# Will this change to a Trainium2 kernel pass its check?

The kernel runs 3 model parts in a row (unet, mamba780, pythia1b) on the 8 cores of one Trainium2 chip. It is written with Tile and Bass and kept as a source tree under src/, which a build step joins into one file. The check builds it, runs it in the instruction-level simulator with the race detector on, and compares the outputs with a reference. The source before the change passes.

## The change

~~~diff
--- a/src/common/stream.py
+++ b/src/common/stream.py
@@ -2,11 +2,12 @@
 TURN = 48
 def ring(k, i):
     return k.sem(f"w{i % RING}")
-def issue(k, first, loads):
+def issue(k, first, loads, queue=None):
+    queue = queue or k.sp
     for i, parts in enumerate(loads, first):
         assert len(parts) == 3
         if i >= RING:
-            k.sp.wait_ge(ring(k, i), TURN * (i // RING))
+            queue.wait_ge(ring(k, i), TURN * (i // RING))
         for dst, src in parts:
-            k.sp.dma_start(out=dst, in_=src).then_inc(ring(k, i), 16)
+            queue.dma_start(out=dst, in_=src).then_inc(ring(k, i), 16)
 
--- a/src/mamba/output.py
+++ b/src/mamba/output.py
@@ -1,7 +1,7 @@
 from src.common.kernel import ACT, ALU, AXIS, BF
 from src.common.stream import RING, TURN, ring
 from src.mamba.config import EPS, INNER, LAST
-from src.mamba.plan import L_O
+from src.unet.plan import L_WO
 def residual_rows(k, bank_a, bank_b):
     s, pe, a = k.sb, k.pe, k.act
     wide, fold, eye, x = bank_a[:].bitcast(BF), bank_b[:].bitcast(BF), s["eye_bf"], s["xrow"]
@@ -34,7 +34,7 @@
     k.pool.tensor_tensor(out, out, k.sb["neghalf"][0 : out.shape[0], 0 : out.shape[1]], ALU.pow).then_inc(pool, 1)
 def partial24(k, bank):
     s, pe, a, p = k.sb, k.pe, k.act, k.pool
-    pe.wait_ge(ring(k, L_O), TURN * (L_O // RING + 1))
+    pe.wait_ge(ring(k, L_WO), TURN * (L_WO // RING + 1))
     pe.wait_ge(k.sem("mg.t"), 1)
     for m in range(3):
         for n in range(3):
--- a/src/mamba/plan.py
+++ b/src/mamba/plan.py
@@ -29,8 +29,8 @@
     ("rs", (P, 3), F32), ("rs24", (24, 1), F32), ("pickx", (P, 80), F32)])
 PLAN += pack("UG", 12288, [("pb2", (P, CH), BF)])
 FIRST = UNET_LOADS
-L_Z, L_ZX, L_U, L_UX, L_BC, L_BCX, L_KP, L_O = range(FIRST, FIRST + 8)
-LOADS = FIRST + 8
+L_Z, L_ZX, L_U, L_UX, L_BC, L_BCX, L_KP = range(FIRST, FIRST + 7)
+LOADS = FIRST + 7
 def _rows(dst, src):
     by = src.rearrange("(r q) n -> r q n", q=160)
     return [(dst[:, 0:8], src.rearrange("(r q) n -> q r n", q=160)[0:128])] + [(dst[:, 8 + h], by[:, 128 + h : 160 : 2]) for h in range(2)]
--- a/src/pythia/ffn.py
+++ b/src/pythia/ffn.py
@@ -5,9 +5,9 @@
 def up(k, bank, blocks):
     s, pe = k.sb, k.pe
     pe.wait_ge(k.sem("pn.m"), 4)
+    for load in (L_UP0, L_UP1):
+        pe.wait_ge(ring(k, load), TURN * (load // RING + 1))
     for j in blocks:
-        load = L_UP0 if j < UP // 2 else L_UP1
-        pe.wait_ge(ring(k, load), TURN * (load // RING + 1))
         for ch in range(CHUNKS):
             mm = pe.matmul(bank[:, TOK * j : TOK * j + TOK], s["wup"][:, ch, 128 * j : 128 * j + 128], s["hm"][:, ch], start=(ch == 0), stop=(ch == 15))
     if UP - 1 in blocks:
--- a/src/pythia/plan.py
+++ b/src/pythia/plan.py
@@ -1,6 +1,7 @@
 from src.common.arena import pack
 from src.common.kernel import BF, F32, P
 from src.mamba.plan import L_KP, LOADS as MAMBA_LOADS
+from src.unet.plan import L_PK
 from src.pythia.config import CHUNKS, HEAD, NROWS, OWN, TOK, UP
 PLAN = pack("PK", 0, [("kT", (P, 2, TOK, 128), BF), ("pwq", (P, CHUNKS, HEAD), BF), ("pwk", (P, CHUNKS, HEAD), BF), ("pwv", (P, CHUNKS, HEAD), BF),
                       ("vp", (P, TOK, HEAD), BF)])
@@ -17,7 +18,8 @@
     ("upb", (P, UP, TOK), F32), ("hid", (P, UP, TOK), BF), ("eye8", (P, 128), BF)])
 PLAN += pack("MA", 0, [("rv", (P, 8, 2 * TOK), F32), ("po", (P, CHUNKS, TOK), F32), ("ysl", (P, 2, TOK), F32),
                           ("y2s", (TOK, HEAD), BF), ("smx", (TOK, 4), F32)])
-L_K, L_Q, L_V, L_VP, L_UP0, L_UP1, L_PO, L_DN0, L_DN1 = range(MAMBA_LOADS, MAMBA_LOADS + 9)
+L_K = L_PK
+L_Q, L_V, L_VP, L_UP0, L_UP1, L_PO, L_DN0, L_DN1 = range(MAMBA_LOADS, MAMBA_LOADS + 8)
 def _thirds(dst, src, cuts):
     return [(dst[:, a:b], src[:, a:b]) for a, b in zip(cuts, cuts[1:])]
 def _rows(x):
@@ -25,12 +27,12 @@
 def early(k):
     past = k.ins["pythia1b_k_past"].rearrange("b o s e -> s (b o) e")
     return [_thirds(k.sb["kp"], past, (0, 8, 16, 24))]
-def attention(k):
+def attention(k, names):
     past = k.ins["pythia1b_v_past"].rearrange("b o s e -> s (b o) e")
-    return [_thirds(k.sb[f"pw{x}"], _rows(k.ins[f"pythia1b_w_{x}"]), (0, 6, 11, 16)) for x in "kqv"] + [_thirds(k.sb["vp"], past, (0, 8, 16, 24))]
+    return [_thirds(k.sb["vp"], past, (0, 8, 16, 24)) if x == "p" else _thirds(k.sb[f"pw{x}"], _rows(k.ins[f"pythia1b_w_{x}"]), (0, 6, 11, 16)) for x in names]
 def up(k, half):
-    cols = slice(512 * half, 512 * half + 512)
-    return [_thirds(k.sb["wup"][:, :, cols], _rows(k.ins["pythia1b_w_up"])[:, :, cols], (0, 6, 11, 16))]
+    cuts = (0, 3, 6, 8) if half == 0 else (8, 11, 14, 16)
+    return [_thirds(k.sb["wup"], _rows(k.ins["pythia1b_w_up"]), cuts)]
 def last(k):
     o, dn = _rows(k.ins["pythia1b_w_o"]), _rows(k.ins["pythia1b_w_down"])
     w = k.sb["pwo"]
--- a/src/schedule.py
+++ b/src/schedule.py
@@ -22,10 +22,13 @@
     warm(k, 22, k.ps[7])
     conv.convolve1(k)
     after_gather(k, 0)
-    stream.issue(k, unet.L_C2, weights[unet.L_C2 : unet.L_QS])
+    stream.issue(k, unet.L_C2, weights[unet.L_C2 : unet.L_PK])
+    stream.issue(k, unet.L_PK, pythia.attention(k, "k"))
     conv.block2(k)
     after_gather(k, 1)
-    stream.issue(k, unet.L_QS, weights[unet.L_QS :])
+    stream.issue(k, unet.L_QS, weights[unet.L_PK :])
+    k.act.wait_ge(arrival(k, 1, "B"), 16)
+    stream.issue(k, unet.L_WO, mamba.output_loads(k), k.act)
     warm(k, 20, k.ps[0])
     conv.convolve2(k)
     conv.block3(k)
@@ -49,9 +52,9 @@
 def mamba_stream(k, y0):
     after_gather(k, 4)
     output.own_rows(k, y0)
-    stream.issue(k, mamba.L_O, mamba.output_loads(k))
-    stream.issue(k, pythia.L_K, pythia.attention(k))
+    stream.issue(k, pythia.L_Q, pythia.attention(k, "qvp"))
     stream.issue(k, pythia.L_UP0, pythia.up(k, 0))
+    stream.issue(k, pythia.L_UP1, pythia.up(k, 1))
 def mamba_layer(k, y0):
     b = k.ps
     k.pe.wait_ge(k.sem("pk.ac"), 6)
@@ -122,7 +125,6 @@
     load_table(k, SQRT)
     k.sp.wait_ge(k.sem("mo.xp"), 1)
     k.sp.wait_ge(k.sem("mg.r24"), 64)
-    stream.issue(k, pythia.L_UP1, pythia.up(k, 1))
     stream.issue(k, pythia.L_PO, pythia.last(k))
     m_output.sum24(k, b[6], b[7])
     rows.partial_pe(k, 0, b[3])
--- a/src/unet/plan.py
+++ b/src/unet/plan.py
@@ -54,8 +54,8 @@
     ("ptc", (P, 4, 512), BF, "MA", 12288),
     ("yT", (P, CHUNKS, 384), BF, "YT", 0),
 ]
-L_C1, L_C2, L_Q, L_QS, L_K, L_KS, L_V, L_VS, L_O = 0, 3, 6, 7, 8, 9, 10, 11, 12
-LOADS = 13
+L_C1, L_C2, L_Q, L_PK, L_QS, L_K, L_KS, L_V, L_VS, L_O, L_WO = 0, 3, 6, 7, 8, 9, 10, 11, 12, 13, 14
+LOADS = 15
 def _rows(dst, src):
     by = src.rearrange("(r q) n -> r q n", q=160)
     return [(dst[:, 0:8], src.rearrange("(r q) n -> q r n", q=160)[0:128])] + [(dst[:, 8 + h], by[:, 128 + h : 160 : 2]) for h in range(2)]
@@ -72,6 +72,6 @@
     last = w["o"].rearrange("(k q) n -> k q n", q=320)[:, 128:192].rearrange("k (x h) n -> k x (h n)", h=2)
     wo = s["wo"]
     out.append([(wo[:, 0:8:2], by[0:128]), (wo[:, 1:8:2], by[192:320]), (wo[:, 8:10].rearrange("p h n -> p (h n)"), last)])
-    assert len(out) == LOADS
+    assert len(out) == LOADS - 2
     return out
 
~~~

## Review

The diff moves several weight loads earlier and renumbers the ring of load semaphores. What does src/schedule.py order around the issue points that the change moves?

~~~text
$ cat -n src/schedule.py | sed -n '1,75p'
1	from src.common import arena, stream
2	from src.common.exchange import GAIN, PIECES, arrival, on_rank0_wait, sends_done
3	from src.common.kernel import BF
4	from src.common.warm import warm
5	from src.common.tables import EXP, GELU, SILU, SQRT, load_table
6	from src.mamba import conv as m_conv, decay, gate, norm, output as m_output, plan as mamba, prep, proj, rows, ssd
7	from src.pythia import attention as p_attention, ffn, norm as p_norm, output as p_output, plan as pythia, prep as p_prep, qkv as p_qkv
8	from src.unet import attention, conv, load, output, plan as unet
9	def after_gather(k, n):
10	    k.sp.wait_ge(arrival(k, n, "B"), 16 * (n // 2 + 1))
11	def unet_layer(k):
12	    load.dmas(k)
13	    weights = unet.loads(k)
14	    stream.issue(k, 0, weights[0 : unet.L_C2])
15	    load.turn(k)
16	    prep.columns_begin(k)
17	    prep.masks(k)
18	    conv.block1(k)
19	    load.late_dmas(k)
20	    k.act.wait_ge(arrival(k, 0, "B"), 16)
21	    prep.dmas(k)
22	    warm(k, 22, k.ps[7])
23	    conv.convolve1(k)
24	    after_gather(k, 0)
25	    stream.issue(k, unet.L_C2, weights[unet.L_C2 : unet.L_QS])
26	    conv.block2(k)
27	    after_gather(k, 1)
28	    stream.issue(k, unet.L_QS, weights[unet.L_QS :])
29	    warm(k, 20, k.ps[0])
30	    conv.convolve2(k)
31	    conv.block3(k)
32	    after_gather(k, 2)
33	    stream.issue(k, mamba.L_Z, mamba.loads(k))
34	    stream.issue(k, pythia.L_KP, pythia.early(k))
35	    k.pool.wait_ge(arrival(k, 2, "B"), 32)
36	    mamba.dt_loads(k)
37	    prep.columns(k, k.ps[7])
38	    prep.diagonals(k)
39	    warm(k, 18, k.ps[5])
40	    attention.run(k, p_prep.dmas)
41	    conv.send(k, 3, "gB", 256)
42	    prep.gains(k)
43	    prep.repeats(k)
44	    k.pe.wait_ge(k.sem("un.h"), 8)
45	    warm(k, 14, k.ps[5])
46	    output.project(k)
47	    p_prep.columns(k, k.ps[5])
48	    p_prep.keys(k, (k.ps[0], k.ps[1]), k.ps[7])
49	def mamba_stream(k, y0):
50	    after_gather(k, 4)
51	    output.own_rows(k, y0)
52	    stream.issue(k, mamba.L_O, mamba.output_loads(k))
53	    stream.issue(k, pythia.L_K, pythia.attention(k))
54	    stream.issue(k, pythia.L_UP0, pythia.up(k, 0))
55	def mamba_layer(k, y0):
56	    b = k.ps
57	    k.pe.wait_ge(k.sem("pk.ac"), 6)
58	    output.turn_rows(k)
59	    norm.squares(k)
60	    proj.first(k, (b[3], b[1], b[2]))
61	    proj.dt(k, b[0])
62	    norm.sums(k, b[7])
63	    proj.channels(k, b[4], 512)
64	    decay.steps(k, b[0])
65	    proj.channels(k, b[5], 640)
66	    decay.cumulate(k, b[0])
67	    decay.fades(k, 0, b[7])
68	    norm.spread(k, b[6])
69	    m_conv.pad(k)
70	    decay.fades(k, 1, b[0])
71	    for x in (2, 0, 1, 3, 4):
72	        m_conv.scale(k, x)
73	    decay.fades(k, 2, b[7])
74	    m_conv.taps(k, 0)
75	    decay.fades(k, 3, b[0])
~~~

Those lines show the loads issued behind gather waits on the sp queue, with the output and pythia weights issued at lines 52 to 54 after gather 4. How long is the ring and what does a ring wait guard?

~~~text
$ cat -n src/common/stream.py | sed -n '1,15p'
1	RING = 8
2	TURN = 48
3	def ring(k, i):
4	    return k.sem(f"w{i % RING}")
5	def issue(k, first, loads):
6	    for i, parts in enumerate(loads, first):
7	        assert len(parts) == 3
8	        if i >= RING:
9	            k.sp.wait_ge(ring(k, i), TURN * (i // RING))
10	        for dst, src in parts:
11	            k.sp.dma_start(out=dst, in_=src).then_inc(ring(k, i), 16)
~~~

The schedule shows the issue points; the placement of destination bytes decides the overlap. Where do the mamba plan lines place the output weight and its neighbours?

~~~text
$ cat -n src/mamba/plan.py | sed -n '1,75p'
1	from concourse import bass
2	from src.common.arena import pack
3	from src.common.kernel import BF, F32, P
4	from src.mamba.config import BC, CH, CHUNKS, DT, DT_END, EXTRA, LAST, MINE, ROWS, U, WIDTH, Z
5	from src.unet.plan import LOADS as UNET_LOADS
6	KC = CHUNKS + EXTRA
7	PLAN = pack("CONST", 4096, [("tri", (P, 128), F32), ("ones_f", (P, 128), F32), ("mask4", (P, 512), BF), ("mask_f", (P, 512), F32)])
8	PLAN += pack("MW", 0, [("win", (P, KC, WIDTH), BF)])
9	PLAN += pack("CONST", 1632, [("tri_bf", (P, 128), BF), ("dah", (P, 18), BF), ("dal", (P, 18), BF), ("gT24", (P, 3, 32), BF)])
10	PLAN += pack("MO", 0, [("wor", (P, 3, CH), BF)])
11	PLAN += pack("UG", 0, [("rx", (ROWS, 3, CH), BF), ("r24", (96, 2, CH), BF), ("link", (P, 384), BF), ("put2", (P, 2, 128), BF), ("pb", (P, 2, CH), BF),
12	                       ("ssg24", (LAST, 8), F32), ("ssg", (P, 8, 3), F32)])
13	PLAN += pack("UG", 9216, [("yb", (P, 3, 512), BF)])
14	PLAN += pack("UG", 15360, [("p24", (96, 512), BF)])
15	PLAN += pack("MA", 7680, [("rb", (P, 3, CH), BF)])
16	PLAN += pack("UA", 6400, [
17	    ("E", (P, 18, 128), BF), ("vald", (P, 3, MINE), BF), ("vald2", (P, 2, MINE), BF), ("S1", (P, MINE), BF), ("S2", (P, MINE), BF),
18	    ("ysum", (P, 2, MINE), F32)])
19	PLAN += pack("UA", 19456, [("wcol", (P, 10), BF), ("pick", (P, 80), BF)])
20	PLAN += pack("UA", 2560, [("xrow", (LAST, CH), BF), ("xres", (P, 12, LAST), BF)])
21	PLAN += pack("MA", 0, [("sq", (P, CHUNKS, 384), BF)])
22	PLAN += pack("MA", 0, [("sz", (P, 3, MINE), BF), ("mg", (P, 3, MINE), BF), ("gT", (P, 3, 384), BF), ("sqj", (P, MINE), BF)])
23	PLAN += pack("MA", 7680, [("Rb", (P, 384), F32), ("uS", (P, 5, 392), BF), ("valT", (P, 3, 384), BF), ("putT", (P, 384), BF), ("getT", (P, 384), BF)])
24	PLAN += pack("MA", 16992, [
25	    ("dg", (P, 20, 128), BF), ("dskip", (P, 3, 128), BF), ("mvrow", (17, 128), BF), ("trow", (4, 640), BF), ("brow3", (1, 18), BF),
26	    ("gcol", (P, 17), F32), ("tapc", (P, 20), F32), ("b18", (P, 18), F32), ("skc", (P, 3), F32), ("rst", (P, 3), F32),
27	    ("dx", (P, 18), F32), ("dl", (P, 18), F32), ("dt", (P, 18), F32), ("da", (P, 18), F32), ("na", (P, 6), F32), ("nrl", (P, 18), F32),
28	    ("tot", (P, 18), F32), ("er", (P, 18), F32), ("de", (P, 18), F32), ("et", (P, 18), F32), ("ssq", (P, 3), F32),
29	    ("rs", (P, 3), F32), ("rs24", (24, 1), F32), ("pickx", (P, 80), F32)])
30	PLAN += pack("UG", 12288, [("pb2", (P, CH), BF)])
31	FIRST = UNET_LOADS
32	L_Z, L_ZX, L_U, L_UX, L_BC, L_BCX, L_KP, L_O = range(FIRST, FIRST + 8)
33	LOADS = FIRST + 8
34	def _rows(dst, src):
35	    by = src.rearrange("(r q) n -> r q n", q=160)
36	    return [(dst[:, 0:8], src.rearrange("(r q) n -> q r n", q=160)[0:128])] + [(dst[:, 8 + h], by[:, 128 + h : 160 : 2]) for h in range(2)]
37	def _extra(dst, src):
38	    last = src[1408:1440].rearrange("(c h) n -> c h n", h=2)
39	    return [(dst[:, 10], src[1280:1408]), (dst[0:96, 11], src[1440:1536]), (dst[0:16, 12:14], last)]
40	def loads(k):
41	    win, w = k.sb["win"], {x: k.ins[f"mamba780_w_{x}"] for x in "zu"}
42	    mine = w["u"][:, bass.ds(k.rank(k.sp) * MINE, MINE)]
43	    out = []
44	    for at, n, src in ((Z, MINE, w["z"]), (U, MINE, mine), (BC, 256, w["u"][:, 3072:3328])):
45	        out += [_rows(win[:, :, at : at + n], src[0:1280]), _extra(win[:, :, at : at + n], src)]
46	    return out
47	def dt_loads(k):
48	    dst, src = k.sb["win"][:, :, DT:DT_END], k.ins["mamba780_w_dt"]
49	    for out, in_ in _rows(dst, src[0:1280]) + _extra(dst, src):
50	        k.pool.dma_start(out=out, in_=in_).then_inc(k.sem("w.dt"), 16)
51	def output_loads(k):
52	    by = k.ins["mamba780_w_o"].rearrange("(m p) n -> p m n", p=128)
53	    return [[(k.sb["wor"][:, m], by[:, m]) for m in range(3)]]
54	def vectors(k):
55	    s, ins = k.sb, {x: k.ins[f"mamba780_{x}"] for x in ("g_a", "taps", "dt_bias", "a_log", "skip", "g_o")}
56	    g, r = ins["g_a"], s["mvrow"]
57	    by = g[0:1280].rearrange("(r q) -> r q", q=160)
58	    out = [(r[0:8, :], by[:, 0:128], False)]
59	    out += [(r[8 + h : 9 + h, :].rearrange("o (r c) -> o r c", r=8), by[:, 128 + h : 160 : 2].unsqueeze(0), True) for h in range(2)]
60	    out += [(r[10:11, :], g[1280:1408].unsqueeze(0), False), (r[11:12, 0:96], g[1440:1536].unsqueeze(0), False)]
61	    out += [(r[12 + h : 13 + h, 0:16], g[1408 + h : 1440 : 2].unsqueeze(0), True) for h in range(2)]
62	    out += [(r[14:17, :], ins["g_o"].rearrange("(m p) -> m p", p=128), False)]
63	    mine = ins["taps"][:, bass.ds(k.rank(k.act) * MINE, MINE)]
64	    out += [(s["trow"][:, 0:384], mine, False), (s["trow"][:, 384:640], ins["taps"][:, 3072:3328], False)]
65	    return out + [(s["brow3"][:, 6 * i : 6 * i + 6], ins[x].unsqueeze(0), False) for i, x in enumerate(("dt_bias", "a_log", "skip"))]
~~~

The ring has 8 semaphores and 48 counts per load, and wor lies in region MO at offset 0. Open hazards: earlier writes to wor, pwk and wup, ring counts with two issuing queues, and stalls on either queue. Which plans place tiles in the regions of those tiles?

~~~text
$ grep -rnE '"(MO|PK|MW|CONST|UG|YT)"|pack\(' src
src/mamba/plan.py:7:PLAN = pack("CONST", 4096, [("tri", (P, 128), F32), ("ones_f", (P, 128), F32), ("mask4", (P, 512), BF), ("mask_f", (P, 512), F32)])
src/mamba/plan.py:8:PLAN += pack("MW", 0, [("win", (P, KC, WIDTH), BF)])
src/mamba/plan.py:9:PLAN += pack("CONST", 1632, [("tri_bf", (P, 128), BF), ("dah", (P, 18), BF), ("dal", (P, 18), BF), ("gT24", (P, 3, 32), BF)])
src/mamba/plan.py:10:PLAN += pack("MO", 0, [("wor", (P, 3, CH), BF)])
src/mamba/plan.py:11:PLAN += pack("UG", 0, [("rx", (ROWS, 3, CH), BF), ("r24", (96, 2, CH), BF), ("link", (P, 384), BF), ("put2", (P, 2, 128), BF), ("pb", (P, 2, CH), BF),
src/mamba/plan.py:13:PLAN += pack("UG", 9216, [("yb", (P, 3, 512), BF)])
src/mamba/plan.py:14:PLAN += pack("UG", 15360, [("p24", (96, 512), BF)])
src/mamba/plan.py:15:PLAN += pack("MA", 7680, [("rb", (P, 3, CH), BF)])
src/mamba/plan.py:16:PLAN += pack("UA", 6400, [
src/mamba/plan.py:19:PLAN += pack("UA", 19456, [("wcol", (P, 10), BF), ("pick", (P, 80), BF)])
src/mamba/plan.py:20:PLAN += pack("UA", 2560, [("xrow", (LAST, CH), BF), ("xres", (P, 12, LAST), BF)])
src/mamba/plan.py:21:PLAN += pack("MA", 0, [("sq", (P, CHUNKS, 384), BF)])
src/mamba/plan.py:22:PLAN += pack("MA", 0, [("sz", (P, 3, MINE), BF), ("mg", (P, 3, MINE), BF), ("gT", (P, 3, 384), BF), ("sqj", (P, MINE), BF)])
src/mamba/plan.py:23:PLAN += pack("MA", 7680, [("Rb", (P, 384), F32), ("uS", (P, 5, 392), BF), ("valT", (P, 3, 384), BF), ("putT", (P, 384), BF), ("getT", (P, 384), BF)])
src/mamba/plan.py:24:PLAN += pack("MA", 16992, [
src/mamba/plan.py:30:PLAN += pack("UG", 12288, [("pb2", (P, CH), BF)])
src/pythia/plan.py:5:PLAN = pack("PK", 0, [("kT", (P, 2, TOK, 128), BF), ("pwq", (P, CHUNKS, HEAD), BF), ("pwk", (P, CHUNKS, HEAD), BF), ("pwv", (P, CHUNKS, HEAD), BF),
src/pythia/plan.py:7:PLAN += pack("MA", 0, [("kp", (P, TOK, HEAD), BF)])
src/pythia/plan.py:8:PLAN += pack("UW", 0, [("wup", (P, CHUNKS, 128 * UP), BF)])
src/pythia/plan.py:9:PLAN += [("wdown", (P, UP, 2048), BF, "MW", 0), ("pwo", (P, 2, 2048), BF, "MW", 32768)]
src/pythia/plan.py:10:PLAN += pack("SPARE", 3712, [("prow", (NROWS, 128), BF), ("pcol", (P, NROWS), F32), ("rot", (64, 64), BF)])
src/pythia/plan.py:11:PLAN += pack("UA", 1280, [("y2row", (TOK, 2048), BF)])
src/pythia/plan.py:12:PLAN += pack("UA", 6400, [
src/pythia/plan.py:18:PLAN += pack("MA", 0, [("rv", (P, 8, 2 * TOK), F32), ("po", (P, CHUNKS, TOK), F32), ("ysl", (P, 2, TOK), F32),
src/common/arena.py:10:def pack(region, byte, tensors):
src/unet/plan.py:5:    ("eye", (P, 128), F32, "CONST", 0),
src/unet/plan.py:6:    ("groups", (P, 512), BF, "CONST", 512),
src/unet/plan.py:8:    ("eye_bf", (P, 128), BF, "CONST", 2560),
src/unet/plan.py:9:    ("ones_bf", (P, 128), BF, "CONST", 2816),
src/unet/plan.py:16:    ("gA", (P, CHUNKS, PITCH), BF, "UG", 0),
src/unet/plan.py:17:    ("gB", (P, CHUNKS, PITCH), BF, "UG", 11520),
src/unet/plan.py:31:    ("gn_hi", (P, 4), BF, "CONST", 1536),
src/unet/plan.py:32:    ("gn_lo", (P, 4), BF, "CONST", 1568),
src/unet/plan.py:33:    ("gn_ms", (P, 2), F32, "CONST", 1600),
src/unet/plan.py:50:    ("inv64", (P, 128), BF, "CONST", 3072),
src/unet/plan.py:52:    ("neghalf", (P, 128), F32, "CONST", 3456),
src/unet/plan.py:53:    ("pt", (P, 2, 4, 512), BF, "UG", 0),
src/unet/plan.py:55:    ("yT", (P, CHUNKS, 384), BF, "YT", 0),
~~~

The grep names the mamba plan's line 10 for MO and the pythia plan's line 5 for PK. The loads now write wor and pwk during the unet layer and all of wup at the mamba stream. Which lines of src touch these tiles or the region UW?

~~~text
$ grep -rnE '"wor"|"pw[kqv]"|pw\{|"wup"|"UW"|"w[cqkvo]1?2?"|w\{c\}|"wo"|"vp"|"kT"' src
src/mamba/output.py:41:            mm = pe.matmul(bank[32 * n : 32 * n + 32, :], s["gT24"][:, m], s["wor"][:, m, 512 * n : 512 * n + 512], start=(m == 0), stop=(m == 2),
src/mamba/rows.py:23:        mm = pe.matmul(bank[:], s["gT"][:, m, 128 * i : 128 * i + 128], s["wor"][:, m, 512 * n : 512 * n + 512], start=(m == 0), stop=(m == 2))
src/mamba/plan.py:10:PLAN += pack("MO", 0, [("wor", (P, 3, CH), BF)])
src/mamba/plan.py:53:    return [[(k.sb["wor"][:, m], by[:, m]) for m in range(3)]]
src/pythia/plan.py:5:PLAN = pack("PK", 0, [("kT", (P, 2, TOK, 128), BF), ("pwq", (P, CHUNKS, HEAD), BF), ("pwk", (P, CHUNKS, HEAD), BF), ("pwv", (P, CHUNKS, HEAD), BF),
src/pythia/plan.py:6:                      ("vp", (P, TOK, HEAD), BF)])
src/pythia/plan.py:8:PLAN += pack("UW", 0, [("wup", (P, CHUNKS, 128 * UP), BF)])
src/pythia/plan.py:30:    return [_thirds(k.sb[f"pw{x}"], _rows(k.ins[f"pythia1b_w_{x}"]), (0, 6, 11, 16)) for x in "kqv"] + [_thirds(k.sb["vp"], past, (0, 8, 16, 24))]
src/pythia/plan.py:33:    return [_thirds(k.sb["wup"][:, :, cols], _rows(k.ins["pythia1b_w_up"])[:, :, cols], (0, 6, 11, 16))]
src/pythia/attention.py:13:            mm = pe.matmul(bank_t[:, b : b + 1], s["kT"][:, m, b], qk[:, 0, m, b : b + 1], start=(b + m == 0), stop=(b == TOK - 1 and m == 1), skip_group_check=True)
src/pythia/attention.py:53:            mm = pe.matmul(bank[:, TOK * m + b : TOK * m + b + 1], s["vp"][:, b, 128 * m : 128 * m + 128], s["pT"][:, b : b + 1],
src/pythia/ffn.py:12:            mm = pe.matmul(bank[:, TOK * j : TOK * j + TOK], s["wup"][:, ch, 128 * j : 128 * j + 128], s["hm"][:, ch], start=(ch == 0), stop=(ch == 15))
src/pythia/qkv.py:5:WEIGHTS = (("pwq", L_Q), ("pwk", L_K), ("pwv", L_V))
src/pythia/prep.py:42:        a.activation(s["kT"][:, m, b0 : b0 + 8].rearrange("p b s -> p (b s)"), bank, ACT.Copy, scale=SCALE).then_inc(ka, 1)
src/unet/output.py:8:    v, s, o, y, g, w, vec = k.dve, k.sb, k.sem("un.o"), k.sem("un.y"), k.sb["gB"], k.sb["wo"], k.sb["vec"]
src/unet/plan.py:10:    ("wc1", (P, CHUNKS, 3, MINE), BF, "UW", 0),
src/unet/plan.py:11:    ("wc2", (P, CHUNKS, 3, MINE), BF, "UW", 9600),
src/unet/plan.py:12:    ("wq", (P, CHUNKS, 192), BF, "UW", 19200),
src/unet/plan.py:13:    ("wk", (P, CHUNKS, 192), BF, "UW", 23040),
src/unet/plan.py:14:    ("wv", (P, CHUNKS, MINE), BF, "UW", 26880),
src/unet/plan.py:15:    ("wo", (P, CHUNKS, MINE), BF, "UW", 30080),
src/unet/plan.py:65:    out = [_rows(s[f"w{c}"][:, :, j], w[c][j]) for c in ("c1", "c2") for j in range(3)]
src/unet/plan.py:69:    out.append(_rows(s["wv"][:, :, 0:128], w["v"][:, bass.ds(odd * 192, 128)]))
src/unet/plan.py:70:    out.append(_rows(s["wv"][:, :, 128:160], w["v"][:, bass.ds(odd * 32 + 128, 32)]))
src/unet/plan.py:73:    wo = s["wo"]
src/unet/conv.py:59:    convolve(k, 0, k.sb["wc1"], L_C1, k.sb["gA"], k.ps[4], k.ps[5], load.vectors)
src/unet/conv.py:71:    convolve(k, 1, k.sb["wc2"], L_C2, k.sb["gB"], k.ps[2], k.ps[3])
src/unet/qkv.py:15:        for bank, name, done in ((0, "wq", "un.q1"), (1, "wk", "un.k1"))])
src/unet/qkv.py:21:            mm = k.pe.matmul(k.ps[3][64 * half : 64 * half + 64, 0:256], k.sb["wq"][:, ch, 128:192], k.sb["gA"][:, ch, at : at + 256],
src/unet/qkv.py:28:            mm = k.pe.matmul(k.ps[2][half : half + 64, :], k.sb["wk"][:, ch, 128:192], k.sb["gA"][:, ch, COL : COL + 512],
src/unet/qkv.py:32:    g, w = k.sb["gA"], k.sb["wv"]
~~~

wor is read at mamba/output.py line 41 and rows.py line 23. The act engine gains a wait on the arrival of gather 1, whose semaphore may be shared with later gathers. Which engine sends the gathers, and does a later gather add to the same arrival semaphore?

~~~text
$ cat -n src/common/exchange.py | sed -n '1,50p'
1	from concourse.replica_groups import get_cc_xor_peer_info
2	from src.common.kernel import CORES
3	PIECES = 64
4	def arrival(k, n, piece):
5	    return k.sem(f"ag{n % 2}{piece}")
6	def gather160(k, n, buf, col, wide, fold, cut):
7	    width = wide.shape[1]
8	    js = width // 128
9	    send = k.pool.remote_dma_broadcast_einops
10	    def straight(piece, a, b):
11	        send(buf[:, 0:8, col + a : col + b], wide[:, a:b], repeat="R p t -> S p R t", remote_sem=arrival(k, n, piece), local_sem=k.sem("agl"))
12	    straight("A", 0, cut)
13	    for h in range(2):
14	        src = fold[h : 32 * js : 2, :]
15	        send(buf[:, 8 + h, col : col + width], src, repeat="R (j c) t -> S (R c) (j t)", sizes={"j": js},
16	             remote_sem=arrival(k, n, "F"), local_sem=k.sem("agl"))
17	    straight("B", cut, width)
18	def engines(rank):
19	    mask = get_cc_xor_peer_info(rank, rank).peer_dma_mask
20	    return [e for e in range(16) if mask >> e & 1]
21	GAIN = sum(len(engines(r)) for r in range(1, CORES))
22	def to_rank0(k, moves, sem):
23	    for arm in k.pool.switch_core_id(n=128):
24	        r = arm.logical % CORES
25	        if r == 0:
26	            k.pool.nop()
27	            continue
28	        peer = get_cc_xor_peer_info(arm.logical, r)
29	        assert peer.peer_dma_mask == sum(1 << e for e in engines(r))
30	        todo = moves(r)
31	        for i, (dst, src) in enumerate(todo):
32	            mask = sum(1 << e for e in engines(r)[i :: len(todo)])
33	            k.pool.remote_dma(dst, src, k.sem(sem), k.sem("p2p"), peer.peer_pid, peer.peer_routing_id, mask)
34	def on_rank0_wait(k, sem, value):
35	    for arm in k.pool.switch_core_id(n=128):
36	        if arm.logical % CORES == 0:
37	            k.pool.wait_ge(k.sem(sem), value)
38	        else:
39	            k.pool.nop()
40	def sends_done(k, calls):
41	    for arm in k.pool.switch_core_id(n=128):
42	        r = arm.logical % CORES
43	        if r:
44	            k.pool.wait_ge(k.sem("p2p"), calls * len(engines(r)))
45	        else:
46	            k.pool.nop()
~~~

The exchange helpers decide the semaphore and the sender. Which instructions on act stand in block2, ahead of the new act wait?

~~~text
$ cat -n src/unet/conv.py | sed -n '1,80p'
1	from src.common.exchange import PIECES, arrival, gather160
2	from src.common.groupnorm import DVE_STEPS, combine, moments, moments_both
3	from src.common.kernel import ACT, ALU, BF
4	from src.common.stream import RING, TURN, ring
5	from src.unet.config import B1, B2, BA, CHUNKS, COL, CUT, G1, G2, GA, S1, S2, ZERO
6	from src.unet import load
7	from src.unet.plan import L_C1, L_C2
8	def convolve(k, c, w, first, g, wide, fold, between=None):
9	    pe, cv = k.pe, k.sem("un.cv")
10	    def taps(chunks, a, b, begin, end):
11	        for j in range(3):
12	            i = first + j
13	            pe.wait_ge(ring(k, i), TURN * (i // RING + 1))
14	            for ch in chunks:
15	                at = COL - 1 + j
16	                mm = pe.matmul(wide[:, a:b], w[:, ch, j, 0:128], g[:, ch, at + a : at + b], start=(begin and j + ch == 0),
17	                               stop=(end and j == 2 and ch == 7), skip_group_check=True)
18	        return mm
19	    pe.wait_ge(arrival(k, c, "A"), 16)
20	    taps(range(8), 0, 256, True, False)
21	    pe.wait_ge(arrival(k, c, "F"), 32)
22	    taps((8, 9), 0, 512, False, False)
23	    pe.wait_ge(arrival(k, c, "B"), 16)
24	    taps(range(8), 256, 512, False, True).then_inc(cv, 1)
25	    if between:
26	        between(k)
27	    for j in range(3):
28	        for ch in range(CHUNKS):
29	            for q in range(4):
30	                at = COL - 1 + j + 128 * q
31	                mm = pe.matmul(fold[32 * q : 32 * q + 32, 0:128], w[:, ch, j, 128:160], g[:, ch, at : at + 128],
32	                               start=(j + ch == 0), stop=(j * CHUNKS + ch == 29), tile_position=(0, 32 * q))
33	    mm.then_inc(cv, 1)
34	def activate(k, n, src0, src1, func):
35	    s, a, h = k.sb, k.act, k.sem("un.h")
36	    if n:
37	        a.wait_ge(k.sem("agl"), PIECES * n)
38	    a.wait_ge(k.sem("gn.dv"), DVE_STEPS * n + 18)
39	    a.activation(s["h0"][:], src0, func, bias=s["gn_bi"][:, 0:1], scale=s["gn_sc"][:, 0:1]).then_inc(h, 1)
40	    a.wait_ge(k.sem("gn.dv"), DVE_STEPS * n + 19)
41	    a.activation(s["h1"][:], src1, func, bias=s["gn_bi"][:, 1:2], scale=s["gn_sc"][:, 1:2]).then_inc(h, 1)
42	def send(k, n, buf, cut):
43	    k.pool.wait_ge(k.sem("un.h"), 2 * n + 2)
44	    gather160(k, n, k.sb[buf], COL, k.sb["h0"][:], k.sb["h1"], cut)
45	def block1(k):
46	    s, vec, v, a = k.sb, k.sb["vec"], k.dve, k.act
47	    wide, fold = k.ps[0][:].bitcast(BF)[:, 0:512], k.ps[1][:].bitcast(BF)[:, 0:128]
48	    v.wait_ge(k.sem("in.pe"), 1)
49	    k.pe.wait_ge(k.sem("in.grp"), 1)
50	    moments_both(k, 0, wide, fold)
51	    load.first_vectors(k)
52	    combine(k, 0, vec[:, G1], vec[:, B1], vec[:, ZERO])
53	    a.wait_ge(k.sem("gn.dv"), 2)
54	    a.copy(s["x0"][:], wide)
55	    a.copy(s["x1"][:], fold)
56	    activate(k, 0, wide, fold, ACT.Silu)
57	    send(k, 0, "gA", CUT)
58	def convolve1(k):
59	    convolve(k, 0, k.sb["wc1"], L_C1, k.sb["gA"], k.ps[4], k.ps[5], load.vectors)
60	def block2(k):
61	    vec, v, cv = k.sb["vec"], k.dve, k.sem("un.cv")
62	    wide, fold = k.ps[4][:], k.ps[5][:, 0:128]
63	    v.wait_ge(k.sem("in.dv"), 9)
64	    for a, src in enumerate((wide, fold)):
65	        v.wait_ge(cv, 1 + a)
66	        moments(k, 1, a, src, vec[:, S1])
67	    combine(k, 1, vec[:, G2], vec[:, B2], vec[:, S1])
68	    activate(k, 1, wide, fold, ACT.Silu)
69	    send(k, 1, "gB", CUT)
70	def convolve2(k):
71	    convolve(k, 1, k.sb["wc2"], L_C2, k.sb["gB"], k.ps[2], k.ps[3])
72	def block3(k):
73	    s, vec, v, cv, dv = k.sb, k.sb["vec"], k.dve, k.sem("un.cv"), k.sem("un.res")
74	    v.wait_ge(k.sem("un.h"), 2)
75	    for a, (out, bank, x) in enumerate((("xn0", k.ps[2][:], "x0"), ("xn1", k.ps[3][:, 0:128], "x1"))):
76	        v.wait_ge(cv, 3 + a)
77	        v.scalar_tensor_tensor(s[out][:], bank, vec[:, S2, a : a + 1], s[x][:], ALU.add, ALU.add).then_inc(dv, 1)
78	        v.wait_ge(dv, 1 + a)
79	        moments(k, 2, a, s[out][:], vec[:, ZERO])
80	    combine(k, 2, vec[:, GA], vec[:, BA], vec[:, ZERO])
~~~

Gather 1 is sent by pool after un.h 4 (conv.py lines 43 and 68), and those act lines precede the new act wait. qkv.py takes its load numbers from the pythia plan, where L_K now equals the unet number 7. How does qkv wait on its three loads?

~~~text
$ cat -n src/pythia/qkv.py | sed -n '1,30p'
1	from src.common.kernel import ALU
2	from src.common.stream import RING, TURN, ring
3	from src.pythia.config import B_K, B_Q, B_V, CHUNKS, ROT, TOK
4	from src.pythia.plan import L_K, L_Q, L_V
5	WEIGHTS = (("pwq", L_Q), ("pwk", L_K), ("pwv", L_V))
6	def project(k, i, bank):
7	    s, pe = k.sb, k.pe
8	    w, load = WEIGHTS[i]
9	    pe.wait_ge(k.sem("pn.h"), 4)
10	    pe.wait_ge(ring(k, load), TURN * (load // RING + 1))
11	    for m in range(2):
12	        for ch in range(CHUNKS):
13	            mm = pe.matmul(bank[:, TOK * m : TOK * m + TOK], s[w][:, ch, 128 * m : 128 * m + 128], s["ha"][:, ch], start=(ch == 0), stop=(ch == 15))
14	    mm.then_inc(k.sem("pq.pe"), 1)
15	def finish(k, banks, bank_r):
16	    s, v, pe, qp, dv = k.sb, k.dve, k.pe, k.sem("pq.pe"), k.sem("pq.dv")
17	    qk = s["qk"]
18	    def biased(out, i, col):
19	        v.wait_ge(qp, 1 + i)
20	        bias = s["pcol"][:, col : col + 2].unsqueeze(2).to_broadcast([128, 2, TOK])
21	        return v.tensor_tensor(out, banks[i][:, 0 : 2 * TOK].rearrange("p (m t) -> p m t", m=2), bias, ALU.add)
22	    biased(qk[:, 0], 0, B_Q).then_inc(dv, 1)
23	    biased(qk[:, 1], 1, B_K).then_inc(dv, 1)
24	    pe.wait_ge(dv, 2)
25	    pe.matmul(bank_r[0 : 2 * ROT, 0 : 2 * TOK], s["rot"][:], qk[0 : 2 * ROT, :, 0, :]).then_inc(qp, 1)
26	    v.wait_ge(qp, 4)
27	    v.tensor_copy(qk[0 : 2 * ROT, :, 0, :], bank_r[0 : 2 * ROT, 0 : 2 * TOK].rearrange("p (i t) -> p i t", i=2)).then_inc(dv, 1)
28	    biased(s["vT"][:], 2, B_V).then_inc(dv, 1)
~~~

WEIGHTS are waited per load. For wup over wo, still open: does gather 4 follow the last matmul that reads wo in UW?

~~~text
$ cat -n src/unet/output.py | sed -n '1,70p'
1	from src.common.exchange import gather160, to_rank0
2	from src.common.kernel import ALU, BF
3	from src.common.project import folded, pieces
4	from src.common.stream import RING, TURN, ring
5	from src.unet.config import BO, COL, MINE
6	from src.unet.plan import L_O
7	def project(k):
8	    v, s, o, y, g, w, vec = k.dve, k.sb, k.sem("un.o"), k.sem("un.y"), k.sb["gB"], k.sb["wo"], k.sb["vec"]
9	    k.pe.wait_ge(ring(k, L_O), TURN * (L_O // RING + 1))
10	    pieces(k, 3, 32, 256, 512, [(k.ps[2], lambda ch: w[:, ch, 0:128], lambda ch, a, b: g[:, ch, COL + a : COL + b], o)])
11	    folded(k, k.ps[3], lambda ch: w[:, ch, 128:160], lambda ch, j: g[:, ch, COL + 128 * j : COL + 128 * j + 128], o)
12	    v.wait_ge(o, 1)
13	    v.scalar_tensor_tensor(s["x0"][:], k.ps[2][:], vec[:, BO, 0:1], s["xn0"][:], ALU.add, ALU.add).then_inc(y, 1)
14	    v.wait_ge(o, 2)
15	    v.scalar_tensor_tensor(s["x1"][:], k.ps[3][:, 0:128], vec[:, BO, 1:2], s["xn1"][:], ALU.add, ALU.add).then_inc(y, 1)
16	    k.pool.wait_ge(y, 2)
17	    gather160(k, 4, s["yT"], 0, s["x0"][:, 0:384], s["x1"], 256)
18	def turn_rows(k):
19	    pe, v, s, o, y = k.pe, k.dve, k.sb, k.sem("un.o"), k.sem("un.y")
20	    bank, eye = k.ps[0][:].bitcast(BF), s["eye_bf"]
21	    pe.wait_ge(y, 2)
22	    for i in range(4):
23	        pe.transpose(bank[:, 128 * i : 128 * i + 128], s["x0"][:, 128 * i : 128 * i + 128], eye[:])
24	    pe.transpose(bank[:, 512:640], s["x1"][:], eye[:]).then_inc(o, 1)
25	    v.wait_ge(o, 3)
26	    v.tensor_copy(s["xt"][:, :, 0:128], bank[:, 0:512].rearrange("p (i c) -> p i c", i=4)).then_inc(y, 1)
27	    v.tensor_copy(s["xt"][:, :, 128:160], bank[:, 512:640].rearrange("p (j c) -> p j c", j=4)).then_inc(y, 1)
28	def rows_view(dram):
29	    return dram.rearrange("(i p) c -> p i c", p=128)
30	def own_rows(k, dram):
31	    k.sp.wait_ge(k.sem("un.y"), 4)
32	    k.sp.dma_start(out=rows_view(dram)[:, :, 0:MINE], in_=k.sb["xt"][:]).then_inc(k.sem("un.own"), 16)
33	def send_rows(k, dram):
34	    k.pool.wait_ge(k.sem("un.y"), 4)
35	    to_rank0(k, lambda r: [(rows_view(dram)[:, :, MINE * r : MINE * r + MINE], k.sb["xt"][:])], "un.rows")
~~~

project ends on pe before un.y 2, and own_rows makes sp wait for un.y 4, after turn_rows on pe, so the wup loads follow the wo matmuls. The unet readers of the weights in UW are known by name but not all by engine. Does qkv.py read wq, wk and wv on pe alone?

~~~text
$ cat -n src/unet/qkv.py | sed -n '1,50p'
1	from src.common.kernel import ACT, ALU
2	from src.common.project import pieces, whole
3	from src.common.stream import RING, TURN, ring
4	from src.unet.config import CHUNKS, COL
5	from src.unet.plan import L_K, L_KS, L_Q, L_QS, L_V, L_VS
6	CUT = 256
7	def loaded(k, i):
8	    k.pe.wait_ge(ring(k, i), TURN * (i // RING + 1))
9	def query_key(k):
10	    g = k.sb["gA"]
11	    loaded(k, L_Q)
12	    loaded(k, L_K)
13	    pieces(k, 2, 32, CUT, 512, [
14	        (k.ps[bank], lambda ch, w=k.sb[name]: w[:, ch, 0:128], lambda ch, a, b: g[:, ch, COL + a : COL + b], k.sem(done))
15	        for bank, name, done in ((0, "wq", "un.q1"), (1, "wk", "un.k1"))])
16	def shared_query(k):
17	    loaded(k, L_QS)
18	    for ch in range(CHUNKS):
19	        for half in range(2):
20	            at = COL + 256 * half
21	            mm = k.pe.matmul(k.ps[3][64 * half : 64 * half + 64, 0:256], k.sb["wq"][:, ch, 128:192], k.sb["gA"][:, ch, at : at + 256],
22	                             start=(ch == 0), stop=(ch == 9), tile_position=(0, 64 * half))
23	    mm.then_inc(k.sem("un.q2"), 1)
24	def shared_key(k):
25	    loaded(k, L_KS)
26	    for ch in range(CHUNKS):
27	        for half in (0, 64):
28	            mm = k.pe.matmul(k.ps[2][half : half + 64, :], k.sb["wk"][:, ch, 128:192], k.sb["gA"][:, ch, COL : COL + 512],
29	                             start=(ch == 0), stop=(ch == 9), tile_position=(0, half))
30	    mm.then_inc(k.sem("un.k2"), 1)
31	def value(k, blocks):
32	    g, w = k.sb["gA"], k.sb["wv"]
33	    loaded(k, L_V)
34	    loaded(k, L_VS)
35	    for t in blocks:
36	        at = 160 * (t % 3)
37	        whole(k, k.ps[4 + t // 3][:, at : at + 160], lambda ch: g[:, ch, COL + 128 * t : COL + 128 * t + 128], lambda ch: w[:, ch, :], k.sem("un.v"))
38	def evacuate(k, act_gap):
39	    s, a, v, qa, qd = k.sb, k.act, k.dve, k.sem("un.qa"), k.sem("un.qd")
40	    a.wait_ge(k.sem("in.dv"), 9)
41	    a.wait_ge(k.sem("un.q1"), 1)
42	    a.activation(s["q0"][:], k.ps[0][:], ACT.Identity, bias=s["bcol"][:, 0:1], scale=0.125).then_inc(qa, 1)
43	    act_gap(k)
44	    a.wait_ge(k.sem("un.k2"), 1)
45	    a.activation(s["ks"][:], k.ps[2][:], ACT.Identity, bias=s["bcol"][:, 3:4]).then_inc(qa, 1)
46	    v.wait_ge(k.sem("un.k1"), 1)
47	    v.tensor_scalar(s["k0"][:], k.ps[1][:], s["bcol"][:, 2:3], None, ALU.add).then_inc(qd, 1)
48	    v.wait_ge(k.sem("un.q2"), 1)
49	    v.tensor_scalar(s["qs"][:], k.ps[3][:, 0:256], 0.125, s["bcol"][:, 1:2], ALU.mult, ALU.add).then_inc(qd, 1)
50	def evacuate_value(k):
~~~

qkv.py issues matmuls on k.pe at lines 21 and 28, and value passes through a helper. project.py is where the pieces, whole and folded helpers stand. Do these helpers put their reads of the UW weights on pe?

~~~text
$ cat -n src/common/project.py | sed -n '1,40p'
1	from src.common.exchange import arrival
2	ALL = range(10)
3	def pieces(k, n, value, cut, width, products):
4	    def part(product, chunks, a, b, first, last):
5	        bank, lhs, rhs, done = product
6	        for ch in chunks:
7	            mm = k.pe.matmul(bank[:, a:b], lhs(ch), rhs(ch, a, b), start=(first and ch == 0), stop=(last and ch == 7), skip_group_check=True)
8	        if last and done is not None:
9	            mm.then_inc(done, 1)
10	    k.pe.wait_ge(arrival(k, n, "A"), value)
11	    for p in products:
12	        part(p, range(8), 0, cut, True, False)
13	    k.pe.wait_ge(arrival(k, n, "F"), 2 * value)
14	    for p in products:
15	        part(p, (8, 9), 0, width, False, False)
16	    k.pe.wait_ge(arrival(k, n, "B"), value)
17	    for p in products:
18	        part(p, range(8), cut, width, False, True)
19	def whole(k, bank, lhs, rhs, done):
20	    for ch in ALL:
21	        mm = k.pe.matmul(bank, lhs(ch), rhs(ch), start=(ch == 0), stop=(ch == 9))
22	    mm.then_inc(done, 1)
23	def folded(k, bank, lhs, rhs, done):
24	    for ch in ALL:
25	        for j in range(4):
26	            mm = k.pe.matmul(bank[32 * j : 32 * j + 32, 0:128], lhs(ch), rhs(ch, j), start=(ch == 0), stop=(ch == 9), tile_position=(0, 32 * j))
27	    mm.then_inc(done, 1)
~~~

The helpers in project.py put their matmuls on k.pe, so their UW reads are on pe ahead of un.y. The detector's rule for unordered increments above a met threshold was not shown and stays open at low weight. Does the changed kernel pass the check?

## Verdict

1. The change issues pwk as load 7 on sp, wor as load 14 on act, and both wup halves in mamba_stream, the halves now cut by chunk.
2. Bytes: a grep shows wor alone in MO. PK holds kT, pwq, pwk, pwv and vp. No earlier reader of either place was found.
3. wup over UW: own_rows makes sp wait for un.y 4, whose last increments follow turn_rows on pe, behind the wo matmuls (unet/output.py lines 10 to 31). The wq, wk and wv matmuls are on k.pe (qkv.py, project.py). Both halves are safe there, and ffn.up waits for both.
4. Counts: w6 carries loads 6, 14 and 22. Act waits 48 before load 14, sp waits 96 before load 22, partial24 waits 96. w7 carries 7, 15 and 23; qkv waits 48, which only load 7 can fill because load 15 waits 48.
5. Stalls: act's wait for gather 1 stands behind the act work that raises un.h for it (conv.py lines 39 to 44 and 68). Load 6 was issued earlier on sp. Load 22 needs load 14, which needs no mamba work. Loads 25 and 26 need 17 and 18.
6. ag1B reaches 32 through gather 3, which follows this core's gather 2 and thus the act wait.
7. The weightiest risk is the semaphore shared by sp and act; its order holds, though the detector's exact rule was not shown. The kernel likely passes.

Forecast: passes.

## The check

~~~text
tile_stack_unet_mamba780_pythia1b.py: 37 modules, 1817 lines
Relative error of output 0 in the simulator: 2.764e-03
Relative error of output 1 in the simulator: 4.701e-03
Relative error of output 2 in the simulator: 5.452e-03
1 passed
~~~

## What the pass rests on

The changed kernel passed with three small relative errors. The wait for L_WO in partial24 now names load 14, issued on act. Which sp or pool lines of src/mamba signal other engines after sp's ring wait, and could order wor for pe without it?

~~~text
$ grep -rnE 'k\.sp\.|sp = |L_WO|mr\.dup|mg\.r24|mg\.t"|mo\.x|k\.sp\b' src/mamba
src/mamba/output.py:4:from src.unet.plan import L_WO
src/mamba/output.py:11:    mm.then_inc(k.sem("mo.xp"), 1)
src/mamba/output.py:13:    a.wait_ge(k.sem("mo.xp"), 1)
src/mamba/output.py:16:        a.copy(by[:, :, 128 + h : 160 : 2], fold[0:LAST, 128 * h : 128 * h + 128].rearrange("p (r c) -> p r c", r=8)).then_inc(k.sem("mo.x"), 1)
src/mamba/output.py:17:    a.wait_ge(k.sem("mo.x"), 2)
src/mamba/output.py:18:    a.copy(x[:, 1280:1536], x[:, 0:256]).then_inc(k.sem("mo.x"), 1)
src/mamba/output.py:22:    pe.wait_ge(k.sem("mo.x"), 3)
src/mamba/output.py:25:    mm.then_inc(k.sem("mo.xp"), 1)
src/mamba/output.py:26:    a.wait_ge(k.sem("mo.xp"), 2)
src/mamba/output.py:27:    a.copy(s["xres"][:].rearrange("p c t -> p (c t)"), turned).then_inc(k.sem("mo.x"), 1)
src/mamba/output.py:37:    pe.wait_ge(ring(k, L_WO), TURN * (L_WO // RING + 1))
src/mamba/output.py:38:    pe.wait_ge(k.sem("mg.t"), 1)
src/mamba/output.py:46:    how = dict(remote_sem=k.sem("mg.r24"), local_sem=k.sem("mg.l"))
src/mamba/output.py:58:    pe.wait_ge(k.sem("mg.r24"), 64)
src/mamba/output.py:64:    v.wait_ge(k.sem("mg.r24"), 64)
src/mamba/output.py:80:    v.wait_ge(k.sem("mo.x"), 4)
src/mamba/rows.py:10:    k.pool.tensor_copy(k.sb["rx"][:, :, 1280:CH], k.sb["rx"][:, :, 0:256]).then_inc(k.sem("mr.dup"), 1)
src/mamba/rows.py:21:        pe.wait_ge(k.sem("mg.t"), 2 if x == 0 else 4)
src/mamba/rows.py:45:    pe.wait_ge(k.sem("mr.dup"), 1)
src/mamba/rows.py:58:    k.sp.wait_ge(k.sem("mr.y"), j + 1)
src/mamba/rows.py:60:        k.sp.dma_start(out=dst, in_=src).then_inc(k.sem("mo.own"), 16)
src/mamba/gate.py:36:        v.tensor_tensor(s["gT24"][:, :, 0:24], src[:, :, 104:128], gain.to_broadcast([128, 3, 24]), ALU.mult).then_inc(k.sem("mg.t"), 1)
src/mamba/gate.py:37:    v.tensor_tensor(s["gT"][:, :, 128 * c : 128 * c + 128], src, gain.to_broadcast([128, 3, 128]), ALU.mult).then_inc(k.sem("mg.t"), 1)
src/mamba/plan.py:42:    mine = w["u"][:, bass.ds(k.rank(k.sp) * MINE, MINE)]
src/mamba/ssd.py:22:    s, pe, sp = k.sb, k.pe, k.sem("ms.pe")
~~~

partial24's lines stand in mamba/output.py around line 37. Which waits of pe stand there before the matmul that reads wor, and does the wait line occur once in the file?

~~~text
$ cat -n src/mamba/output.py | sed -n '7,62p'
7	    wide, fold, eye, x = bank_a[:].bitcast(BF), bank_b[:].bitcast(BF), s["eye_bf"], s["xrow"]
8	    for ch in range(10):
9	        dst = wide[0:LAST, 128 * ch : 128 * ch + 128] if ch < 8 else fold[0:LAST, 128 * (ch - 8) : 128 * (ch - 7)]
10	        mm = pe.transpose(dst, s["yT"][:, ch, 384 - LAST : 384], eye[:])
11	    mm.then_inc(k.sem("mo.xp"), 1)
12	    by = x[:, 0:1280].rearrange("p (r q) -> p r q", q=160)
13	    a.wait_ge(k.sem("mo.xp"), 1)
14	    a.copy(by[:, :, 0:128], wide[0:LAST, 0:1024].rearrange("p (r q) -> p r q", q=128))
15	    for h in range(2):
16	        a.copy(by[:, :, 128 + h : 160 : 2], fold[0:LAST, 128 * h : 128 * h + 128].rearrange("p (r c) -> p r c", r=8)).then_inc(k.sem("mo.x"), 1)
17	    a.wait_ge(k.sem("mo.x"), 2)
18	    a.copy(x[:, 1280:1536], x[:, 0:256]).then_inc(k.sem("mo.x"), 1)
19	def residual_turn(k, bank):
20	    s, pe, a, eye, x = k.sb, k.pe, k.act, k.sb["eye_bf"], k.sb["xrow"]
21	    turned = bank[:].bitcast(BF)[:, 0 : 12 * LAST]
22	    pe.wait_ge(k.sem("mo.x"), 3)
23	    for ch in range(12):
24	        mm = pe.transpose(turned[:, LAST * ch : LAST * ch + LAST], x[:, 128 * ch : 128 * ch + 128], eye[0:LAST, 0:LAST])
25	    mm.then_inc(k.sem("mo.xp"), 1)
26	    a.wait_ge(k.sem("mo.xp"), 2)
27	    a.copy(s["xres"][:].rearrange("p c t -> p (c t)"), turned).then_inc(k.sem("mo.x"), 1)
28	def scale(k, out, sums, dv, value, pool):
29	    v = k.dve
30	    v.tensor_reduce(out, sums, AXIS.X, ALU.add).then_inc(dv, 1)
31	    v.wait_ge(dv, value - 1)
32	    v.tensor_scalar(out, out, 1.0 / INNER, EPS, ALU.mult, ALU.add).then_inc(dv, 1)
33	    k.pool.wait_ge(dv, value)
34	    k.pool.tensor_tensor(out, out, k.sb["neghalf"][0 : out.shape[0], 0 : out.shape[1]], ALU.pow).then_inc(pool, 1)
35	def partial24(k, bank):
36	    s, pe, a, p = k.sb, k.pe, k.act, k.pool
37	    pe.wait_ge(ring(k, L_WO), TURN * (L_WO // RING + 1))
38	    pe.wait_ge(k.sem("mg.t"), 1)
39	    for m in range(3):
40	        for n in range(3):
41	            mm = pe.matmul(bank[32 * n : 32 * n + 32, :], s["gT24"][:, m], s["wor"][:, m, 512 * n : 512 * n + 512], start=(m == 0), stop=(m == 2),
42	                           tile_position=(0, 32 * n))
43	    mm.then_inc(k.sem("mo.pe24"), 1)
44	    a.wait_ge(k.sem("mo.pe24"), 1)
45	    a.copy(s["p24"][:], bank[0:96, :]).then_inc(k.sem("mo.p24"), 1)
46	    how = dict(remote_sem=k.sem("mg.r24"), local_sem=k.sem("mg.l"))
47	    p.wait_ge(k.sem("mg.sq"), 1)
48	    p.remote_dma_broadcast_einops(s["ssg24"][:].unsqueeze(2), s["ssq"][128 - LAST : 128, 2:3], repeat="R p i -> S p R i", **how)
49	    p.wait_ge(k.sem("mo.p24"), 1)
50	    for n in range(3):
51	        dst = s["r24"][:, :, 512 * n : 512 * n + 512]
52	        p.remote_dma_broadcast_einops(dst, s["p24"][32 * n : 32 * n + LAST, :], repeat="R (h a) c -> S (R a) h c", sizes={"h": 2}, **how)
53	def squares_scale(k):
54	    k.dve.wait_ge(k.sem("mr.s"), 16)
55	    scale(k, k.sb["rs"][:], k.sb["ssg"][:].rearrange("p r i -> p i r"), k.sem("mr.dv"), 2, k.sem("mr.pool"))
56	def sum24(k, bank, bank_s):
57	    s, pe, v, dv = k.sb, k.pe, k.dve, k.sem("mo.dv24")
58	    pe.wait_ge(k.sem("mg.r24"), 64)
59	    for ch in range(12):
60	        for h in range(2):
61	            mm = pe.matmul(bank[:, LAST * ch : LAST * ch + LAST], s["r24"][:, h, 128 * ch : 128 * ch + 128], s["pick"][0:96, 32 + 24 * h : 56 + 24 * h],
62	                           start=(h == 0), stop=(h == 1))
~~~

Before the matmul that reads wor, output.py shows two waits of pe in partial24, at lines 37 and 38; the mg.t increments come from v in gate.py, and the load wait occurs once. No printed line of src/mamba has sp signal pe after load 14. Does the check still pass when line 37 is gone?

Line 37 of src/mamba/output.py makes pe wait until w6 reads 96, that is until load 14, the wor load that the change issues on act, has landed after load 6. rows.partial_pe reads wor later on pe without a load wait of its own. Without line 37, mg.t orders the matmul behind gate work on v, not behind the DMA write of wor. The race detector should then report the DMA write and the pe read of wor as unordered, although the data likely lands long before the read.

~~~diff
--- a/src/mamba/output.py
+++ b/src/mamba/output.py
@@ -34,7 +34,6 @@
     k.pool.tensor_tensor(out, out, k.sb["neghalf"][0 : out.shape[0], 0 : out.shape[1]], ALU.pow).then_inc(pool, 1)
 def partial24(k, bank):
     s, pe, a, p = k.sb, k.pe, k.act, k.pool
-    pe.wait_ge(ring(k, L_WO), TURN * (L_WO // RING + 1))
     pe.wait_ge(k.sem("mg.t"), 1)
     for m in range(3):
         for n in range(3):
~~~

The build should succeed and the simulator likely stops with a RaceCondition between the DMA write of wor and the pe matmul of partial24 at lines 41 and 42 of src/mamba/output.py.

~~~text
tile_stack_unet_mamba780_pythia1b.py: 37 modules, 1816 lines
Relative error of output 0 in the simulator: 2.764e-03
Relative error of output 1 in the simulator: 4.701e-03
Relative error of output 2 in the simulator: 5.452e-03
1 passed
~~~

The kernel still passed without the wait at line 37, so another order covers wor in the detector's eyes, and its source is unseen. A candidate page is 05-dma-engines.md, which treats HWDGE ordering.

~~~text
$ cat -n docs/trainium-docs/engines/05-dma-engines.md | sed -n '129,136p'
(library or docs, not printed)
~~~

The second candidate is the wait for load 26 in ffn.up, since chunks 8 to 15 of wup now come from it. Before ffn.up, pythia's prep waits on pe may order act's queue. Which waits does pythia/prep.py take after its act DMAs?

~~~text
$ cat -n src/pythia/prep.py | sed -n '6,45p'
6	NVEC = len(ROWS) + 4
7	def dmas(k):
8	    s, ld, ins = k.sb, k.sem("pp.ld"), k.ins
9	    at = 0
10	    for name, n in ROWS:
11	        k.act.dma_start(out=s["prow"][at : at + n, :], in_=ins[f"pythia1b_{name}"].rearrange("(k p) -> k p", p=128)).then_inc(ld, 16)
12	        at += n
13	    for row, name in ((COS, "cos"), (SIN, "sin")):
14	        for half in (0, ROT):
15	            k.act.dma_start(out=s["prow"][row : row + 1, half : half + ROT], in_=ins[f"pythia1b_{name}"]).then_inc(ld, 16)
16	def columns(k, bank):
17	    s, pe, v, dv = k.sb, k.pe, k.dve, k.sem("pp.dv")
18	    b, eye, rot = bank[:].bitcast(BF), s["eye"], s["rot"]
19	    pe.wait_ge(k.sem("pp.ld"), 16 * NVEC)
20	    pe.transpose(b[:, 0:NROWS], s["prow"][:], s["eye_bf"][0:NROWS, 0:NROWS]).then_inc(k.sem("pp.pe"), 1)
21	    v.wait_ge(k.sem("pp.pe"), 1)
22	    v.tensor_copy(s["pcol"][:], b[:, 0:NROWS]).then_inc(dv, 1)
23	    cos, sin = s["pcol"][:, COS : COS + 1], s["pcol"][:, SIN : SIN + 1]
24	    v.wait_ge(dv, 1)
25	    v.tensor_scalar(sin[32:64], sin[32:64], -1.0, None, ALU.mult).then_inc(dv, 1)
26	    v.tensor_scalar(rot[:], eye[0:64, 0:64], cos[0:64], None, ALU.mult).then_inc(dv, 1)
27	    v.wait_ge(dv, 3)
28	    v.scalar_tensor_tensor(rot[:, 0:32], eye[0:64, 32:64], sin[0:64], rot[:, 0:32], ALU.mult, ALU.add).then_inc(dv, 1)
29	    v.scalar_tensor_tensor(rot[:, 32:64], eye[0:64, 0:32], sin[0:64], rot[:, 32:64], ALU.mult, ALU.add).then_inc(dv, 1)
30	def keys(k, banks, spare):
31	    s, pe, a, kp, ka = k.sb, k.pe, k.act, k.sem("pk.pe"), k.sem("pk.ac")
32	    pe.wait_ge(ring(k, L_KP), TURN * (L_KP // RING + 1))
33	    for g in range(6):
34	        m, b0, bank = g // 3, 8 * (g % 3), banks[g % 2][:].bitcast(BF)
35	        if g >= 2:
36	            pe.wait_ge(ka, g - 1)
37	        for i in range(8):
38	            mm = pe.transpose(bank[:, 128 * i : 128 * i + 128], s["kp"][:, b0 + i, 128 * m : 128 * m + 128], s["eye_bf"][:])
39	        mm.then_inc(kp, 1)
40	        warm(k, 3, spare)
41	        a.wait_ge(kp, g + 1)
42	        a.activation(s["kT"][:, m, b0 : b0 + 8].rearrange("p b s -> p (b s)"), bank, ACT.Copy, scale=SCALE).then_inc(ka, 1)
43	def gains(k):
44	    for i in range(4):
45	        src = k.sb["pcol"][:, CHUNKS * i : CHUNKS * i + CHUNKS].unsqueeze(2).to_broadcast([128, CHUNKS, TOK])
~~~

The break of the wor wait passed, so the next one must not be covered by a later DMA on sp that pe waits for before ffn.up. Where does src issue DMAs on sp, and which semaphores do they raise?

~~~text
$ grep -rnE 'sp\.(dma_start|nop|wait_ge)|sync\.dma_start' src
src/mamba/rows.py:58:    k.sp.wait_ge(k.sem("mr.y"), j + 1)
src/mamba/rows.py:60:        k.sp.dma_start(out=dst, in_=src).then_inc(k.sem("mo.own"), 16)
src/schedule.py:10:    k.sp.wait_ge(arrival(k, n, "B"), 16 * (n // 2 + 1))
src/schedule.py:126:    k.sp.wait_ge(k.sem("mo.xp"), 1)
src/schedule.py:127:    k.sp.wait_ge(k.sem("mg.r24"), 64)
src/schedule.py:155:    k.sp.wait_ge(k.sem("un.own"), 16)
src/schedule.py:173:    k.sp.wait_ge(k.sem("mo.own"), 16 * 9)
src/schedule.py:182:        k.nc.sync.dma_start(out=k.outs[i], in_=dram[:, :])
src/schedule.py:200:    k.nc.sync.dma_start(out=k.outs[2], in_=k.sb["y2row"][:])
src/unet/output.py:31:    k.sp.wait_ge(k.sem("un.y"), 4)
src/unet/output.py:32:    k.sp.dma_start(out=rows_view(dram)[:, :, 0:MINE], in_=k.sb["xt"][:]).then_inc(k.sem("un.own"), 16)
src/unet/load.py:12:    k.sp.dma_start(out=s["xt"][:], in_=ins["unet_x"].rearrange("(i p) c -> p i c", p=128)).then_inc(ld, 16)
src/unet/load.py:13:    k.sp.dma_start(out=s["groups_f"][:], in_=table[:, 128:640]).then_inc(k.sem("in.g"), 16)
~~~

prep.py lines 11 to 19 likely explain the pass: pe waits for act DMAs issued after wor's. The sp lines showed no semaphore that pe awaits between load 26 and ffn.up. Does dropping load 26 from the wait in ffn.up fail?

The loop in src/pythia/ffn.py makes pe wait for loads 25 and 26 before the matmuls of up. The change cuts wup by chunk, so each of the eight blocks reads chunks 8 to 15, which load 26 writes. Without L_UP1 in the loop, pe waits for load 25, which sp issues before load 26 and which says nothing of its end. The next sp weights, loads 27 to 29, are awaited in pythia/output.py, whose partial follows both up calls in schedule.py. The DMA writes of load 26 and the matmuls should then be unordered.

~~~diff
--- a/src/pythia/ffn.py
+++ b/src/pythia/ffn.py
@@ -5,7 +5,7 @@
 def up(k, bank, blocks):
     s, pe = k.sb, k.pe
     pe.wait_ge(k.sem("pn.m"), 4)
-    for load in (L_UP0, L_UP1):
+    for load in (L_UP0,):
         pe.wait_ge(ring(k, load), TURN * (load // RING + 1))
     for j in blocks:
         for ch in range(CHUNKS):
~~~

The build should succeed, and the simulator likely stops with a RaceCondition between a DMA write of load 26 into wup and a pe matmul of ffn.up at line 12 of src/pythia/ffn.py.

~~~text
tile_stack_unet_mamba780_pythia1b.py: 37 modules, 1817 lines
E   concourse.bass_interp.WorkerRaceCondition: Worker process crashed during simulation: 1 (exit code 1), 2 (exit code 1), 3 (exit code 1), 4 (exit code 1), 5 (exit code 1), 6 (exit code 1), 7 (exit code 1), 8 (exit code 1)
E   Worker 1 raised bass_rust.RaceCondition: Single-core race (core 0)
E   READ(timed_kernel/wup_216) without proper synchronization with prior op WRITE(timed_kernel/wup_216) that updates w2 to 160, but this READ only waited on w2 >= 144. The prior op is SDMA packets on HWDGE queue of SP (qSPDynamicHW) engines 0,1,2,3,4,5,6,7,8,9,10,11,12,13,14,15 (#78 on engine 0).
E   Prior Instruction I-1670 :  SP DMACopy wait:S[w2]>=144 out=[dt.bfloat16@timed_kernel/wup_216_set+8192:[[16384, 128], [1024, 3], [1, 1024]]] in=[dt.bfloat16@pythia1b_w_up_set+1048576:[[1024, 128], [131072, 3], [1, 1024]]] queue=qSPDynamicHW mode=Copy oob_is_err=True cce_op=AluOpType.bypass single_packet=False ant_dge_precooked=True  update:S[w2]+=16 layer=timed_kernel
E   Current Instruction I-2827 :  PE Matmult out=[dt.float32@bank6_set:[[512, 128], [1, 24]]] in=[dt.bfloat16@timed_kernel/hm_225_set+192:[[384, 128], [1, 24]], dt.bfloat16@timed_kernel/wup_216_set+8192:[[16384, 128], [1, 128]]] start_tensor_calc=False stop_tensor_calc=False tile_size=(128, 128) tile_position=(0, 0)  layer=timed_kernel
E   Prior WRITE AP: PhysicalAccessPattern(ap=[[16384, 128], [1024, 3], [1, 1024]], offset=8192, dtype=dt.bfloat16, dynamic_ap_info=None, memref='timed_kernel/wup_216', memsetref='timed_kernel/wup_216_set', shape_register=None, bass_ap=None)
E   Current READ AP: PhysicalAccessPattern(ap=[[16384, 128], [1, 128]], offset=8192, dtype=dt.bfloat16, dynamic_ap_info=None, memref='timed_kernel/wup_216', memsetref='timed_kernel/wup_216_set', shape_register=None, bass_ap=None)
E   Shadow view of prior WRITE:1575
E   Shadow view of current READ:2212
E   Prior Instruction Traceback:
E     File "test_sim_stack_unet_mamba780_pythia1b.py", line 1161, in test_tile_stack_unet_mamba780_pythia1b
E       _rtest()
E     File "test_sim_stack_unet_mamba780_pythia1b.py", line 867, in test_tile_stack_unet_mamba780_pythia1b
E       _ret = tile_stack_unet_mamba780_pythia1b_kernel(tc, ins, outs)
E     File "src/main.py:9, in tile_stack_unet_mamba780_pythia1b_kernel
E       schedule__run(common_kernel__Kernel(tc, ins, outs))
E     File "src/schedule.py:193, in schedule__run
E       schedule__mamba_stream(k, y0)
E     File "src/schedule.py:57, in schedule__mamba_stream
E       common_stream__issue(k, pythia_plan__L_UP1, pythia_plan__up(k, 1))
E     File "src/common/stream.py:12, in common_stream__issue
E       queue.dma_start(out=dst, in_=src).then_inc(common_stream__ring(k, i), 16)
E   Current Instruction Traceback:
E     File "test_sim_stack_unet_mamba780_pythia1b.py", line 1161, in test_tile_stack_unet_mamba780_pythia1b
E       _rtest()
E     File "test_sim_stack_unet_mamba780_pythia1b.py", line 867, in test_tile_stack_unet_mamba780_pythia1b
E       _ret = tile_stack_unet_mamba780_pythia1b_kernel(tc, ins, outs)
E     File "src/main.py:9, in tile_stack_unet_mamba780_pythia1b_kernel
E       schedule__run(common_kernel__Kernel(tc, ins, outs))
E     File "src/schedule.py:195, in schedule__run
E       schedule__pythia_layer(k)
E     File "src/schedule.py:143, in schedule__pythia_layer
E       pythia_ffn__up(k, b[6], range(0, 4))
E     File "src/pythia/ffn.py:12, in pythia_ffn__up
E       mm = pe.matmul(bank[:, pythia_config__TOK * j : pythia_config__TOK * j + pythia_config__TOK], s["wup"][:, ch, 128 * j : 128 * j + 128], s["hm"][:, ch], start=(ch == 0), stop=(ch == 15))
E   caused by RuntimeError: in instruction I-2827: OpDebugInfo(OpDebugInfoData { op_name: None, tensorizer_id: None, filename: Some("tile_stack_unet_mamba780_pythia1b.py"), lineno: Some(953), bass_funcname: Some("pythia_ffn__up"), kernel_name: Some("test_tile_stack_unet_mamba780_pythia1b:timed_kernel"), 
E   (The other workers' errors are in this exception's `raised`, and on stderr.)
1 failed
~~~

## Why

The change cuts wup by chunk, so each block of ffn.up reads bytes from both loads, 25 and 26. The passing version makes pe wait for both in src/pythia/ffn.py. With load 26 dropped from that wait, the detector raised RaceCondition: a DMA of load 26 on the SP queue raises w2 to 160, while the wup read had waited only for 144. The runs do not isolate the change's other orders.

The first try slipped in its search for another order before wor's read: it looked at sp and pool lines of src/mamba and left out the later act DMAs in src/pythia/prep.py, whose pp.ld pe awaits. They may explain the pass, which no run isolates.

In the source before the change and in the changed version that passed, each ffn.up block waited for every load writing the wup bytes it read; the run that omitted one failed.

Read before the verdict: src/schedule.py:1-75, src/common/stream.py:1-15, src/mamba/plan.py:1-75, src/common/exchange.py:1-50, src/unet/conv.py:1-80, src/pythia/qkv.py:1-30, src/unet/output.py:1-70, src/unet/qkv.py:1-50, src/common/project.py:1-40.
